# Will this change to a Trainium2 kernel pass its check?

The kernel runs 3 model parts in a row (gemma, jetmoe, whisper) on the 8 cores of one Trainium2 chip. It is written with Tile and Bass and kept as a source tree under src/, which a build step joins into one file. The check builds it, runs it in the instruction-level simulator with the race detector on, and compares the outputs with a reference. The source before the change passes.

## The change

~~~diff
--- a/src/common/stream.py
+++ b/src/common/stream.py
@@ -9,23 +9,24 @@
         self.sems = [tc.alloc_semaphore(f"stream{n}") for n in range(SEMAPHORES)]
     def restart(self):
         self.cursor = 0
-    def room(self, name, shape, dtype, fill=False):
+    def room(self, name, shape, dtype):
         t = self._next(name, shape, dtype)
-        if fill:
-            self.nc.vector.memset(t[:], 0.0)
-        else:
-            self.nc.vector.memset(t[0:1, 0, 0:1], 0.0)
+        self.nc.vector.memset(t[0:1, 0, 0:1], 0.0)
         return t
-    def _next(self, name, shape, dtype):
+    def later(self, name, shape, dtype):
+        at = self._take(shape, dtype)
+        return lambda: self.arena.raw(name, shape, dtype, at)
+    def _take(self, shape, dtype):
         need = width(dtype)
         for n in shape[1:]:
             need *= n
         need = (need + 63) // 64 * 64
         if self.cursor + need > self.size:
             self.cursor = 0
-        t = self.arena.raw(name, shape, dtype, self.base + self.cursor)
         self.cursor += need
-        return t
+        return self.base + self.cursor - need
+    def _next(self, name, shape, dtype):
+        return self.arena.raw(name, shape, dtype, self._take(shape, dtype))
     def load(self, name, shape, dtype, *sources):
         t = self._next(name, shape, dtype)
         sem = self.sems[self.turn % len(self.sems)]
--- a/src/jetmoe/combine.py
+++ b/src/jetmoe/combine.py
@@ -1,12 +1,12 @@
+from src.common.kernel import ALU
 from src.common.order import mm
-from src.jetmoe.config import D, SHARED_TILES, SLOT_TILES
+from src.jetmoe.config import BOTH, D
 def tile(k, i, slots, y, hsT, sd, send):
     at = slice(i * 128, i * 128 + 128)
     for n in range(0, D, 512):
         ps = k.acc([128, 512])
-        pairs = [(hsT[m][0:w, at], sd[m][0:w, n : n + 512]) for m, (_, w) in enumerate(SHARED_TILES)]
-        pairs += [(slots.back[m][0:w, i, :], y[m][0:w, n : n + 512]) for m, (_, w) in enumerate(SLOT_TILES)]
-        k.matmuls(ps[:], pairs)
-        k.evac(send[:, n : n + 512], ps[:])
-        yield mm(4, 512)
+        cut = slice(n, n + 512)
+        k.matmuls(ps[:], [(hsT[0][:, at], sd[:, cut]), (slots.back[:, i, :], y[0][:, cut]), (hsT[1][0:BOTH, at], y[1][0:BOTH, cut])])
+        k.nc.vector.tensor_tensor(send[:, cut], ps[:], send[:, cut], ALU.add)
+        yield mm(3, 512)
 
--- a/src/jetmoe/config.py
+++ b/src/jetmoe/config.py
@@ -5,10 +5,12 @@
 INNER = 2816
 FT = INNER // 128
 SHARED = 176
-SHARED_TILES = ((0, 128), (128, SHARED - 128))
+TOKENS = 512
 CAP = 160
+REST = CAP - 128
+BOTH = REST + SHARED - 128
 BLOCK = 384
-SLOT_TILES = ((0, 128), (128, CAP - 128))
+SLOT_TILES = ((0, 128), (128, REST))
 EPS = 1e-5
 CUTS = [(PARTS, 0, 128), (PARTS - 16, 128, WIDTH)]
 ALL8 = ("core_a", "core_b", "hbm")
--- a/src/jetmoe/gates.py
+++ b/src/jetmoe/gates.py
@@ -1,6 +1,6 @@
-from src.common.arena import BF16, F32
+from src.common.arena import BF16, F32, I32
 from src.common.kernel import ALU
-from src.jetmoe.config import CAP, SLOT_TILES, TT
+from src.jetmoe.config import CAP, TOKENS, TT
 class Slots:
     def __init__(self, k):
         self.g = k.place("m_small", [128, TT], BF16)
@@ -8,33 +8,35 @@
     def make(self, k):
         nc, c, g = k.nc, k.consts, self.g
         small = lambda dtype, at: k.place("m_small", [128, TT], dtype, at=at)
-        m, one, scan, pos = (small(F32, 32 * n) for n in (1, 2, 3, 4))
+        m, one, scan, self.pos = (small(F32, 32 * n) for n in (1, 2, 3, 4))
         nc.vector.tensor_scalar(m[:], g[:], 0.0, None, ALU.not_equal)
         nc.vector.memset(one[:], 1.0)
         nc.vector.tensor_tensor_scan(scan[:], one[:], m[:], 0.0, ALU.mult, ALU.add)
-        own, before = small(BF16, 160), small(BF16, 192)
+        own, before, all_ = small(BF16, 160), small(BF16, 192), small(BF16, 224)
         nc.vector.tensor_copy(own[:], m[:])
         nc.vector.tensor_tensor(before[:], scan[:], m[:], ALU.subtract)
+        nc.vector.tensor_copy(all_[:], scan[:])
         tri = k.place("m_tri", [128, 2, 128], BF16)
         nc.vector.tensor_scalar(tri[:, 0, :], c.ramp[:, 0:128], c.row[:, 0:1], None, ALU.is_ge)
         nc.vector.memset(tri[:, 1, :], 1.0)
         ps = k.tr([128, 8], F32)
         nc.tensor.matmul(ps[:, 0:TT], tri[:, 0, :], own[:], start=True, stop=False)
         nc.tensor.matmul(ps[:, 0:TT], tri[:, 1, :], before[:], start=False, stop=True)
-        nc.vector.tensor_tensor(pos[:], ps[:, 0:TT], m[:], ALU.mult)
-        nc.vector.tensor_scalar_add(pos[:], pos[:], -1.0)
+        nc.tensor.matmul(ps[:, TT : TT + 1], tri[:, 1, :], all_[:, TT - 1 : TT], start=True, stop=True)
+        nc.vector.tensor_tensor(self.pos[:], ps[:, 0:TT], m[:], ALU.mult)
+        nc.vector.tensor_scalar_add(self.pos[:], self.pos[:], -1.0)
+        count = k.place("m_small", [128, 1], I32, at=256)
+        nc.vector.tensor_copy(count[:], ps[:, TT : TT + 1])
+        self.count = nc.values_load(count[0:1, 0:1], min_val=0, max_val=TOKENS)
         wide = [128, TT, CAP]
         self.pick = k.place("m_pick", wide, BF16)
         nc.vector.tensor_tensor(
-            self.pick[:], c.ramp[:, 0:CAP].unsqueeze(1).broadcast_to(wide), pos[:].unsqueeze(2).broadcast_to(wide), ALU.is_equal)
-        scaled = k.place("m_scaled", wide, BF16)
-        nc.vector.tensor_tensor(scaled[:], self.pick[:], g[:].unsqueeze(2).broadcast_to(wide), ALU.mult)
-        self.back = []
-        for n, (at, w) in enumerate(SLOT_TILES):
-            ps = k.tr([128, TT, 128])
-            for i in range(TT):
-                nc.tensor.transpose(ps[0:w, i, :], scaled[:, i, at : at + w], c.ident[:])
-            b = k.place(f"m_back{n}", [128, TT, 128], BF16)
-            k.evac(b[0:w], ps[0:w])
-            self.back.append(b)
+            self.pick[:], c.ramp[:, 0:CAP].unsqueeze(1).broadcast_to(wide), self.pos[:].unsqueeze(2).broadcast_to(wide), ALU.is_equal)
+        self.scaled = k.place("m_scaled", wide, BF16)
+        nc.vector.tensor_tensor(self.scaled[:], self.pick[:], g[:].unsqueeze(2).broadcast_to(wide), ALU.mult)
+        ps = k.tr([128, TT, 128])
+        for i in range(TT):
+            nc.tensor.transpose(ps[:, i, :], self.scaled[:, i, 0:128], c.ident[:])
+        self.back = k.place("m_back", [128, TT, 128], BF16)
+        k.evac(self.back[:], ps[:])
 
--- a/src/jetmoe/layer.py
+++ b/src/jetmoe/layer.py
@@ -2,15 +2,15 @@
 from src.common.arena import BF16
 from src.common.kernel import ALU
 from src.common.order import Event
-from src.jetmoe import combine, dispatch, experts, gates, shared
-from src.jetmoe.config import BLOCKS, CAP, CUTS, D, EPS, FT, KT, PARTS, SHARED_TILES, TT, WIDTH
+from src.jetmoe import combine, dispatch, experts, overflow, shared
+from src.jetmoe.config import BLOCKS, CAP, CUTS, D, EPS, FT, KT, PARTS, TT, WIDTH
 SCATTERED, GATHERED = 8000, 6000
 class JetMoe:
     def __init__(self, k, gemma):
         self.k, self.gemma = k, gemma
         self.h_all = k.place("m_h_all", [128, TT, 2304], BF16)
-        self.send = [k.place("send", [128, D], BF16, at=4608 * (i % 2)) for i in range(TT)]
-        self.recv = [k.place("recv", [128, D], BF16, at=4608 * i) for i in range(TT)]
+        self.send = [k.place("m_send", [128, D], BF16, at=4096 * i) for i in range(TT)]
+        self.recv = [k.place("m_recv", [128, D], BF16, at=4096 * i) for i in range(TT)]
         self.hsT = [k.place(f"m_hsT{m}", [128, 512], BF16) for m in range(2)]
         self.y1 = k.place("g_own", [PARTS, TT, WIDTH], BF16)
         self.ready = [Event() for _ in range(TT)]
@@ -47,7 +47,7 @@
             hT = yield from shared.turned(k, self.h_all, i, self.gain)
             if hs is not None:
                 yield from shared.back(k, hs, i - 1, self.hsT)
-            hs = yield from shared.product(k, hT, i, self.w)
+            hs = yield from shared.product(k, hT, i, self.w, self.slots)
         yield 0, 800
         yield from shared.back(k, hs, TT - 1, self.hsT)
         k.line.fire(self.shared, 0)
@@ -60,6 +60,10 @@
         yield self.ready[TT - 1]
         yield from dispatch.taken(k, self.h_all, self.slots, self.gain, hgT)
         yield self.shared
+        for send in self.send:
+            k.nc.gpsimd.memset(send[:], 0.0)
+        overflow.add(k, self.slots, self.h_all, self.gain, self.send)
+        shared.load_rest(k, y[1])
         yield from experts.hidden(k, hgT, self.blocks, hid)
         yield from experts.shrink(k, hid, self.down, yT, y)
         exchange = round3()
--- /dev/null
+++ b/src/jetmoe/overflow.py
@@ -0,0 +1,57 @@
+from src.common.arena import BF16, F32
+from src.common.kernel import ACT, ALU
+from src.jetmoe.config import CAP, D, FT, KT, TOKENS, TT
+PASS = 128
+PASSES = -(-(TOKENS - CAP) // PASS)
+def add(k, slots, h_all, gain, send):
+    with k.tc.If(slots.count > CAP):
+        pos = k.place("o_pos", [128, TT], F32)
+        k.nc.vector.tensor_scalar_add(pos[:], slots.pos[:], -float(CAP))
+        with k.tc.For_i(0, PASSES):
+            one_pass(k, slots, pos, h_all, gain, send)
+            k.nc.vector.tensor_scalar_add(pos[:], pos[:], -float(PASS))
+def one_pass(k, slots, pos, h_all, gain, send):
+    nc, c = k.nc, k.consts
+    wide = [128, TT, PASS]
+    pick, scaled, back = (k.place("o_pick", wide, BF16, at=1024 * n) for n in range(3))
+    nc.vector.tensor_tensor(
+        pick[:], c.ramp[:, 0:PASS].unsqueeze(1).broadcast_to(wide), pos[:].unsqueeze(2).broadcast_to(wide), ALU.is_equal)
+    nc.vector.tensor_tensor(scaled[:], pick[:], slots.g[:].unsqueeze(2).broadcast_to(wide), ALU.mult)
+    ps = k.tr([128, TT, 128])
+    for i in range(TT):
+        nc.tensor.transpose(ps[:, i, :], scaled[:, i, :], c.ident[:])
+    nc.vector.tensor_copy(back[:], ps[:])
+    hgT = k.place("o_hgT", [128, KT, PASS], BF16)
+    for kt in range(KT):
+        ps = k.fold([128, PASS])
+        k.matmuls(ps[:], ((h_all[:, i, kt * 128 : kt * 128 + 128], pick[:, i, :]) for i in range(TT)))
+        nc.vector.tensor_scalar(hgT[:, kt, :], ps[:], gain[:, kt : kt + 1], None, ALU.mult)
+    sums = [k.acc([128, 4, PASS]) for _ in range(4)]
+    for f in range(FT):
+        w = [k.place("o_w", [128, KT, 128], BF16, at=4096 * n) for n in range(2)]
+        for t, name in zip(w, ("gate", "up")):
+            src = k.ins[f"jetmoe_w_{name}"][0].rearrange("(k p) f -> p k f", p=128)
+            nc.sync.dma_start(out=t[:], in_=src[:, :, f * 128 : f * 128 + 128])
+        down = k.place("o_w", [128, D], BF16, at=8192)
+        nc.sync.dma_start(out=down[:], in_=k.ins["jetmoe_w_down"][0][f * 128 : f * 128 + 128, :])
+        ps = k.fold([128, 2, PASS])
+        for n, t in enumerate(w):
+            k.matmuls(ps[:, n, :], ((t[:, kt, :], hgT[:, kt, :]) for kt in range(KT)))
+        act, hid = k.place("o_act", [128, PASS], F32), k.place("o_hid", [128, PASS], BF16)
+        nc.scalar.activation(act[:], ps[:, 0, :], ACT.Silu)
+        nc.vector.tensor_tensor(hid[:], act[:], ps[:, 1, :], ALU.mult)
+        for n in range(KT):
+            nc.tensor.matmul(sums[n // 4][:, n % 4, :], down[:, n * 128 : n * 128 + 128], hid[:], start=f == 0, stop=f == FT - 1, skip_group_check=True)
+    yT, y = k.place("o_w", [128, KT, PASS], BF16), k.place("o_w", [128, D], BF16, at=4096)
+    for n in range(4):
+        nc.vector.tensor_copy(yT[:, 4 * n : 4 * n + 4, :], sums[n][:])
+        ps = k.tr([128, 4, 128])
+        for j in range(4):
+            nc.tensor.transpose(ps[:, j, :], yT[:, 4 * n + j, :], c.ident[:])
+        nc.vector.tensor_copy(y[:, n * 512 : n * 512 + 512], ps[:].rearrange("p j d -> p (j d)"))
+    for i in range(TT):
+        for n in range(0, D, 512):
+            ps = k.acc([128, 512])
+            k.matmuls(ps[:], [(back[:, i, :], y[:, n : n + 512])])
+            nc.vector.tensor_tensor(send[i][:, n : n + 512], ps[:], send[i][:, n : n + 512], ALU.add)
+
--- a/src/jetmoe/shared.py
+++ b/src/jetmoe/shared.py
@@ -1,13 +1,15 @@
 from src.common.arena import BF16, F32
 from src.common.kernel import ACT, ALU
 from src.common.order import mm
-from src.jetmoe.config import D, KT, SHARED, SHARED_TILES
+from src.jetmoe.config import BOTH, CAP, D, KT, REST, SHARED
 def load(k):
     half = lambda n: lambda t: t[:, :, n, :]
     w = [(half(n), k.ins[f"jetmoe_w_{name}"].rearrange("(k p) f -> p k f", p=128)) for n, name in enumerate(("sg", "su"))]
     return k.stream.load("s_gu", [128, KT, 2, SHARED], BF16, *w)
 def load_down(k):
-    return [k.stream.load("s_sd", [n, D], BF16, k.ins["jetmoe_w_sd"][at : at + n, :]) for at, n in SHARED_TILES]
+    return k.stream.load("s_sd", [128, D], BF16, k.ins["jetmoe_w_sd"][0:128, :])
+def load_rest(k, y):
+    k.nc.sync.dma_start(out=y[REST:BOTH, :], in_=k.ins["jetmoe_w_sd"][128:SHARED, :])
 def turned(k, h_all, i, gain):
     hT = k.place("m_hT", [128, KT, 128], BF16, at=4096 * (i % 2))
     for a in range(0, KT, 8):
@@ -17,20 +19,22 @@
         k.nc.vector.tensor_tensor(hT[:, a : a + 8, :], ps[:], gain[:, a : a + 8].unsqueeze(2).broadcast_to([128, 8, 128]), ALU.mult)
         yield mm(8, 128)
     return hT
-def product(k, hT, i, w):
+def product(k, hT, i, w, slots):
     nc = k.nc
     ps = k.acc([128, 2, SHARED])
     k.matmuls(ps[:].rearrange("p n f -> p (n f)"), ((hT[:, kt, :], w[:, kt].rearrange("p n f -> p (n f)")) for kt in range(KT)))
     t = k.place("m_silu", [128, SHARED], F32, at=704 * (i % 2))
     nc.scalar.activation(t[:], ps[:, 0, :], ACT.Silu)
-    hs = k.place("m_hs", [128, SHARED], BF16, at=352 * (i % 2))
-    nc.vector.tensor_tensor(hs[:], t[:], ps[:, 1, :], ALU.mult)
+    hs = k.place("m_hs", [128, 128 + BOTH], BF16, at=416 * (i % 2))
+    nc.vector.tensor_tensor(hs[:, 0:128], t[:, 0:128], ps[:, 1, 0:128], ALU.mult)
+    nc.vector.tensor_tensor(hs[:, CAP : 128 + BOTH], t[:, 128:SHARED], ps[:, 1, 128:SHARED], ALU.mult)
+    nc.vector.tensor_copy(hs[:, 128:CAP], slots.scaled[:, i, 128:CAP])
     yield mm(KT, 2 * SHARED)
     return hs
 def back(k, hs, i, hsT):
     ps = k.tr([128, 2, 128])
-    for m, (at, n) in enumerate(SHARED_TILES):
-        k.nc.tensor.transpose(ps[0:n, m, :], hs[:, at : at + n], k.consts.ident[:])
+    for m, n in enumerate((128, BOTH)):
+        k.nc.tensor.transpose(ps[0:n, m, :], hs[:, m * 128 : m * 128 + n], k.consts.ident[:])
         k.evac(hsT[m][0:n, i * 128 : (i + 1) * 128], ps[0:n, m, :])
     yield 150
 
--- a/src/plan.py
+++ b/src/plan.py
@@ -7,18 +7,19 @@
     ("g_own", 3072), ("g_x1", 6144), ("g_y0", 3072), ("g_gain", 1536), ("g_row", 256), ("g_h", 1536), ("g_shard", 1152), ("row_junk", 768), ("row_sum", 1536),
     ("g_stat", 32),
 )
-SLOTS = (("m_small", 512), ("m_pick", 1280), ("m_back0", 1024), ("m_back1", 1024), ("m_hsT0", 1024), ("m_hsT1", 1024))
+SLOTS = (("m_small", 512), ("m_pick", 1280), ("m_scaled", 1280), ("m_back", 1024), ("m_hsT0", 1024), ("m_hsT1", 1024))
 ATTENTION = (
     ("g_qT", 2048), ("g_kT", 2048), ("g_v", 2048), ("g_mixT", 2048), ("cosT", 2048), ("sinT", 2048), ("cos_in", 1024), ("sin_in", 1024),
     ("g_rot", 4096), ("g_th", 3072), ("g_p", 3072), ("g_pT", 1536), ("g_cs", 1024), ("g_soft", 128),
 )
-FFN = (("g_hid", 9216), ("g_gelu", 4096), ("gap", 8320), ("m_tri", 512), ("m_scaled", 1280), ("m_hs", 704), ("m_silu", 1408))
-EXPERT = (("m_hgT", 5120), ("m_hidT", 7040), ("m_y", 8192), ("m_act", 1280))
+FFN = (("g_hid", 9216), ("g_gelu", 4096), ("gap", 8320), ("m_tri", 512), ("m_hs", 832), ("m_silu", 1408))
+EXPERT = (("m_hgT", 5120), ("m_hidT", 7040), ("m_y", 8192), ("m_act", 1280), ("w_x", 4608))
+OVERFLOW = (("o_w", 12288), ("o_pick", 3072), ("o_hgT", 4096), ("o_act", 512), ("o_hid", 256), ("o_pos", 32))
 WHISPER = (
-    ("w_x", 1536), ("w_hT", 1920), ("w_qT", 576), ("w_kT", 576), ("w_v", 640), ("w_sc", 1920), ("w_p", 3072), ("w_pT", 2304), ("w_mix", 640),
+    ("w_hT", 1920), ("w_qT", 576), ("w_kT", 576), ("w_v", 640), ("w_sc", 1920), ("w_p", 3072), ("w_pT", 2304), ("w_mix", 640),
     ("w_mixT", 576), ("w_part", 2560), ("w_hid", 960), ("w_small", 512), ("w_st", 64), ("w_tail", 192), ("w_mask", 384),
 )
-TRAFFIC = (("w_h", 3 * 3072), ("w_recv", 3 * 2560), ("w_every", 512))
+TRAFFIC = (("w_h", 2 * 3072), ("w_recv", 3 * 2560), ("w_every", 512))
 def stack(spans, base, items):
     for name, size in items:
         spans[name] = (base, size)
@@ -30,13 +31,16 @@
     for items in (CONSTS, ROWS, SLOTS, (("w_ckT", 4608), ("w_cv", 3840), ("send", 9216), ("recv", 18432))):
         at = stack(s, at, items)
     regions = (
-        ((("g_hT", 18432),), (("m_h_all", 18432),), TRAFFIC),
+        ((("g_hT", 18432),), (("m_h_all", 18432),), (("m_recv", 16384),), TRAFFIC),
         (ATTENTION, FFN, EXPERT, WHISPER, (("c_tmp", 1024), ("c_tmp2", 32))),
     )
     for region in regions:
         at = max(stack(s, at, items) for items in region)
     s["c_mask"] = (s["m_hsT0"][0], 1536)
     s["vec_rows"] = (s["send"][0], 256)
+    s["m_send"] = (s["send"][0], 16384)
+    s["w_h0"] = (s["g_x1"][0], 3072)
+    stack(s, s["m_hidT"][0], OVERFLOW)
     s["m_hT"], s["m_yT"] = (s["m_y"][0], 8192), (s["m_hgT"][0], 5120)
     s["every_y1"] = (s["send"][0], 9216 + 18432)
     s["g_junk"] = (s["send"][0] + 4608, 4608)
--- a/src/schedule.py
+++ b/src/schedule.py
@@ -35,8 +35,14 @@
         moe = JetMoe(k, gemma)
         moe.load()
         whisper.load()
-        every = k.stream.room("every", [128, 8, 4, WIDTH], BF16, fill=True)
+        every = k.stream.later("every", [128, 8, 4, WIDTH], BF16)
         rounds = k.exchange
+        def filled_with_zeros(t):
+            for r in range(8):
+                k.nc.gpsimd.memset(t[:, r], 0.0)
+            y0_room.append(t)
+            return t
+        y0_room = []
         def main():
             gemma.prepare()
             yield from gemma.attend(rounds.open([*gemma.recv[0:4], gemma.hT], 8), whisper.memory.turn())
@@ -48,7 +54,7 @@
             second = rounds.open([*gemma.recv[4:8], moe.h_all], 8)
             k.line.spawn(moe.share(), rank=8)
             yield from gemma.outer(second, moe.take_over(second))
-            yield from moe.main(lambda: rounds.open([*moe.recv, whisper.h_all[0], every], 6))
+            yield from moe.main(lambda: rounds.open([*moe.recv, whisper.h_all[0], filled_with_zeros(every())], 6))
             yield moe.finished[0]
             yield from whisper.main(rounds.current, moe.y1[0:64, 0, :], handed, last_round, crossing)
         every_y1, filled = [], Event()
@@ -61,7 +67,7 @@
             k.line.fire(filled, 0)
         def handed():
             k.line.spawn(room_for_y1(), rank=4)
-            k.line.spawn(collected(k, rounds.current, gemma.rows.y0, every, outs[0]), rank=4, delay=5000)
+            k.line.spawn(collected(k, rounds.current, gemma.rows.y0, y0_room[0], outs[0]), rank=4, delay=5000)
         def last_round():
             yield filled
             rounds.open([*whisper.buffers, *every_y1], SENDS + 1)
--- a/src/whisper/layer.py
+++ b/src/whisper/layer.py
@@ -9,7 +9,7 @@
         self.k = k
         self.memory = memory.Memory(k)
         self.remembered = Event()
-        self.h_all = [k.place("w_h", [128, BLOCKS * WIDTH], BF16, at=3072 * i) for i in range(3)]
+        self.h_all = [k.place("w_h0", [128, BLOCKS * WIDTH], BF16), *(k.place("w_h", [128, BLOCKS * WIDTH], BF16, at=3072 * i) for i in range(2))]
         self.recv = [k.place("w_recv", [128, D], BF16, at=2560 * i) for i in range(3)]
         self.every = k.place("w_every", [128, 8, 16], F32)
         self.buffers = [*self.h_all, *self.recv, self.every]
@@ -50,7 +50,7 @@
         k, c = self.k, self.cols
         nc = k.nc
         mask = selfattn.mask(k)
-        xs = [k.place("g_x1", [128, WIDTH], F32, at=1536 * i)[0:PARTS, :] for i in range(4)]
+        xs = [k.place("w_x", [128, WIDTH], F32, at=1536 * (i % 3))[0:PARTS, :] for i in range(4)]
         st = [k.place("g_row", [128, 8], F32, at=32 * i) for i in range(3)]
         nc.vector.memset(xs[0], 0.0)
         for p, a, b in CUTS:
~~~

## Review

The diff moves memory in src/plan.py, delays the tile "every", and adds an If and For_i path in overflow.py. Which files make up src/, so that both sides of each moved tile can be opened?

~~~text
$ wc -l src/*
    1 src/NAME
  206 src/build.py
   35 src/common/arena.py
   33 src/common/consts.py
   45 src/common/exchange.py
   46 src/common/kernel.py
    6 src/common/norms.py
   42 src/common/order.py
   55 src/common/rows.py
   49 src/common/stream.py
   44 src/gemma/attention.py
   19 src/gemma/config.py
   39 src/gemma/ffn.py
   47 src/gemma/front.py
   97 src/gemma/layer.py
   42 src/gemma/qkv.py
   38 src/gemma/stages.py
   11 src/jetmoe/combine.py
   23 src/jetmoe/config.py
   12 src/jetmoe/dispatch.py
   46 src/jetmoe/experts.py
   39 src/jetmoe/gates.py
   77 src/jetmoe/layer.py
   35 src/jetmoe/shared.py
    8 src/main.py
   44 src/plan.py
   74 src/schedule.py
   28 src/whisper/config.py
   80 src/whisper/cross.py
   16 src/whisper/ffn.py
   78 src/whisper/layer.py
   39 src/whisper/memory.py
   61 src/whisper/selfattn.py
   58 src/whisper/steps.py
   34 src/whisper/vectors.py
 1607 total
~~~

The list shows 35 files, with src/common/arena.py at 35 lines, but not how tiles are placed. How does src/common/arena.py turn a span into a tile, and does a tile placed on used bytes wait for the earlier one?

~~~text
$ cat -n src/common/arena.py | sed -n '1,35p'
1	import concourse.bass as bass
2	from concourse import mybir
3	F32 = mybir.dt.float32
4	BF16 = mybir.dt.bfloat16
5	I32 = mybir.dt.int32
6	KB = 1024
7	SBUF_BYTES = 206 * KB
8	BANK = 2 * KB
9	def width(dtype):
10	    return 2 if dtype == BF16 else 4
11	class Arena:
12	    def __init__(self, tc, stack, spans):
13	        self.tc, self.spans = tc, spans
14	        self.pool = stack.enter_context(tc.tile_pool(name="arena", bufs=1))
15	        self.banks = stack.enter_context(tc.tile_pool(name="banks", bufs=1, space=bass.MemoryType.PSUM))
16	        self.turn = {}
17	        self.count = 0
18	    def place(self, name, shape, dtype, at=0):
19	        offset, size = self.spans[name]
20	        need = width(dtype)
21	        for n in shape[1:]:
22	            need *= n
23	        assert at + need <= size, f"{name}: {at} + {need} > {size}"
24	        assert offset + size <= SBUF_BYTES, f"{name} ends at {offset + size}"
25	        return self.raw(name, shape, dtype, offset + at)
26	    def raw(self, name, shape, dtype, offset):
27	        self.count += 1
28	        full = [128, *shape[1:]]
29	        t = self.pool.tile(full, dtype, name=f"{name}_{self.count}", offset=offset)
30	        return t
31	    def bank(self, ring, shape, dtype=F32):
32	        i = self.turn.get(ring, 0)
33	        self.turn[ring] = i + 1
34	        self.count += 1
35	        return self.banks.tile([128, *shape[1:]], dtype, name=f"ps{self.count}", offset=ring[i % len(ring)] * BANK)
~~~

src/common/arena.py shows that tiles are made with pool.tile at fixed offsets (line 29) and banks in rings (line 35), but not whether an overlap waits. src/schedule.py opens rounds over lists of buffers. What does opening a round in src/common/exchange.py do to its buffers, and which semaphores does it use?

~~~text
$ cat -n src/common/exchange.py | sed -n '1,45p'
1	from concourse import mybir
2	from concourse.replica_groups import get_cc_xor_peer_info
3	Pool = mybir.EngineType.Pool
4	ALL = [list(range(8))]
5	SCATTER = "R (S a) d -> S (R a) d"
6	GATHER = "R p f -> S p R f"
7	GATHER_ROWS = "R (b a) n -> S (R a) (b n)"
8	class Round:
9	    def __init__(self, tc, cc):
10	        self.tc, self.cc, self.free = tc, cc, list(cc.sems)
11	    def _send(self, out, in_, **pattern):
12	        sem = self.free.pop(0)
13	        n = self.cc.remote_dma_broadcast_einops(out, in_, remote_sem=sem, **pattern)
14	        return lambda: self.cc.wait_inc(sem, n, acquire=[out])
15	    def scatter(self, recv, send):
16	        return self._send(recv, send, rearrange=SCATTER, sizes={"S": 8})
17	    def gather(self, every, mine):
18	        return self._send(every, mine, repeat=GATHER)
19	    def gather_rows(self, every, mine, blocks):
20	        return self._send(every, mine, repeat=GATHER_ROWS, sizes={"b": blocks})
21	    def to_first(self, every, mine):
22	        sem = self.free.pop(0)
23	        for arm in self.tc.SwitchCoreId([Pool]):
24	            rank = arm.logical % 8
25	            peers = {r: get_cc_xor_peer_info(arm.logical, rank ^ r, node_id_4=arm.node_id_4) for r in range(8) if r != rank}
26	            if rank:
27	                to = peers[0]
28	                self.cc.remote_dma(
29	                    every[:, rank], mine, remote_sem=sem, pid=to.peer_pid, routing_id=to.peer_routing_id, dma_engine_mask=to.peer_dma_mask)
30	            else:
31	                self.cc.wait_entry_barrier(synchronizes=[every])
32	                self.cc.wait_inc(sem, sum(p.peer_dma_mask.bit_count() for p in peers.values()), acquire=[every])
33	class Exchange:
34	    def __init__(self, tc):
35	        self.tc, self.context = tc, None
36	    def open(self, outs, sends):
37	        self.close()
38	        self.context = self.tc.collective(replica_groups=ALL, shared_outs=[t[:, :] if len(t.shape) == 2 else t[:] for t in outs], sems=sends)
39	        self.current = Round(self.tc, self.context.__enter__())
40	        return self.current
41	    def close(self):
42	        if self.context:
43	            assert not self.current.free, f"{len(self.current.free)} sends of the round are missing"
44	            self.context.__exit__(None, None, None)
45	            self.context = None
~~~

src/common/exchange.py shows that a round hands its tiles to tc.collective as shared_outs (line 38) and that senders pop semaphores from a list. In src/jetmoe/layer.py, where are h_all, send and recv last read and first written around round3()?

~~~text
$ cat -n src/jetmoe/layer.py | sed -n '1,77p'
1	from src.common import rows
2	from src.common.arena import BF16
3	from src.common.kernel import ALU
4	from src.common.order import Event
5	from src.jetmoe import combine, dispatch, experts, gates, shared
6	from src.jetmoe.config import BLOCKS, CAP, CUTS, D, EPS, FT, KT, PARTS, SHARED_TILES, TT, WIDTH
7	SCATTERED, GATHERED = 8000, 6000
8	class JetMoe:
9	    def __init__(self, k, gemma):
10	        self.k, self.gemma = k, gemma
11	        self.h_all = k.place("m_h_all", [128, TT, 2304], BF16)
12	        self.send = [k.place("send", [128, D], BF16, at=4608 * (i % 2)) for i in range(TT)]
13	        self.recv = [k.place("recv", [128, D], BF16, at=4608 * i) for i in range(TT)]
14	        self.hsT = [k.place(f"m_hsT{m}", [128, 512], BF16) for m in range(2)]
15	        self.y1 = k.place("g_own", [PARTS, TT, WIDTH], BF16)
16	        self.ready = [Event() for _ in range(TT)]
17	        self.finished = [Event() for _ in range(TT)]
18	        self.shared = Event()
19	    @property
20	    def gain(self):
21	        return self.gemma.cols[:, 36:54]
22	    def load(self):
23	        k = self.k
24	        self.w = shared.load(k)
25	        self.blocks, self.down = experts.load(k)
26	        k.stream.restart()
27	        self.sd = shared.load_down(k)
28	    def take_over(self, round2):
29	        k, g = self.k, self.gemma
30	        def stage(i, landed, recv):
31	            landed()
32	            k.line.hold(8)
33	            yield from g.rows.last(i, recv)
34	            x = g.rows.y0[0:PARTS, i, :]
35	            h = k.place("g_h", [128, WIDTH], BF16, at=768 * (i % 2))
36	            yield from rows.rms(k, h[0:PARTS, :], x, g.rows.st[4 + i], CUTS, D, EPS)
37	            arrived = round2.gather_rows(self.h_all[:, i, :], h[0:PARTS, :], BLOCKS)
38	            k.line.hold()
39	            yield 100, GATHERED
40	            arrived()
41	            k.line.fire(self.ready[i], 0)
42	        return stage
43	    def share(self):
44	        k, hs = self.k, None
45	        for i in range(TT):
46	            yield self.ready[i]
47	            hT = yield from shared.turned(k, self.h_all, i, self.gain)
48	            if hs is not None:
49	                yield from shared.back(k, hs, i - 1, self.hsT)
50	            hs = yield from shared.product(k, hT, i, self.w)
51	        yield 0, 800
52	        yield from shared.back(k, hs, TT - 1, self.hsT)
53	        k.line.fire(self.shared, 0)
54	    def main(self, round3):
55	        k = self.k
56	        hgT = k.place("m_hgT", [128, KT, CAP], BF16)
57	        hid = k.place("m_hidT", [128, FT, CAP], BF16)
58	        yT = k.place("m_yT", [128, KT, CAP], BF16)
59	        y = [k.place("m_y", [128, D], BF16, at=4096 * m) for m in range(2)]
60	        yield self.ready[TT - 1]
61	        yield from dispatch.taken(k, self.h_all, self.slots, self.gain, hgT)
62	        yield self.shared
63	        yield from experts.hidden(k, hgT, self.blocks, hid)
64	        yield from experts.shrink(k, hid, self.down, yT, y)
65	        exchange = round3()
66	        for i in range(TT):
67	            yield from combine.tile(k, i, self.slots, y, self.hsT, self.sd, self.send[i])
68	            landed = exchange.scatter(self.recv[i][:], self.send[i][:])
69	            k.line.spawn(self.finish(i, landed), rank=1 if i == 0 else 4, delay=SCATTERED)
70	    def finish(self, i, landed):
71	        k = self.k
72	        landed()
73	        ps = k.fold([128, WIDTH])[0:PARTS, :]
74	        rows.fold(k, ps, self.recv[i], BLOCKS, WIDTH, D)
75	        k.nc.vector.tensor_tensor(self.y1[0:PARTS, i, :], ps, self.gemma.rows.y0[0:PARTS, i, :], ALU.add)
76	        yield 800
77	        k.line.fire(self.finished[i], 0)
~~~

src/jetmoe/layer.py shows h_all, send and recv placed in the constructor (lines 11-13), round3 opened after experts.shrink (line 65), and send written per tile by combine (line 67). A rule for manual offsets may stand in a page of the docs. Which lines of docs/ name pool.tile, tc.If, For_i or tc.collective?

~~~text
$ grep -rnE 'pool\.tile\(|tc\.If|For_i|tc\.collective|values_load' docs
(library or docs, not printed)
~~~

The grep pointed to docs/trainium-docs/programming-models/02-tile.md lines 48-135. What does that page say of offset tiles and control flow?

~~~text
$ cat -n docs/trainium-docs/programming-models/02-tile.md | sed -n '46,122p'
(library or docs, not printed)
~~~

02-tile.md lines 48-64 say that Tile delays the first write of an offset tile until overlapping tiles written before it are no longer used, but that the build deadlocks if an If uses a tile written ahead of it and also writes a second tile overlapping the first. Hazards now open: tile lifetimes across the If, send and w_h0 inside open rounds, the ring place of every, and acc banks. Where in lib/ does the collective stand?

~~~text
$ grep -rnE 'def (values_load|If|For_i|manual_schedule|collective)\(' lib/concourse
(library or docs, not printed)
~~~

The search pointed to lib/concourse/tile.py line 2266 for the collective. What lifetime does the collective give its shared_outs, so that a memset of send on bytes of round 2's buffers before round 3 opens can be judged?

~~~text
$ cat -n lib/concourse/tile.py | sed -n '2266,2345p'
(library or docs, not printed)
~~~

lib/concourse/tile.py line 2324 starts the allocation that signals a barrier at opening, and lines 2266-2345 did not yet show when shared_outs are given back. What do lines 2346-2425 say of those outs and of the waits at opening?

~~~text
$ cat -n lib/concourse/tile.py | sed -n '2346,2425p'
(library or docs, not printed)
~~~

lib/concourse/tile.py lines 2346-2375 say that, except on HBM pairs, the opening barrier's first step carries the shared outs, and that the body's first operation waits for the last step. Who else places tiles on g_x1, send and recv in src/, and which loads and rooms fill the ring, in what order?

~~~text
$ grep -rnE 'stream\.|g_x1|g_junk|"send"|"recv"' src
src/jetmoe/experts.py:11:            gate_up.append(k.stream.load(f"m_{name}", [128, KT, w], BF16, src))
src/jetmoe/experts.py:15:        down.append(k.stream.load("m_down", [128, FT, w], BF16, src))
src/jetmoe/layer.py:12:        self.send = [k.place("send", [128, D], BF16, at=4608 * (i % 2)) for i in range(TT)]
src/jetmoe/layer.py:13:        self.recv = [k.place("recv", [128, D], BF16, at=4608 * i) for i in range(TT)]
src/jetmoe/layer.py:26:        k.stream.restart()
src/jetmoe/shared.py:8:    return k.stream.load("s_gu", [128, KT, 2, SHARED], BF16, *w)
src/jetmoe/shared.py:10:    return [k.stream.load("s_sd", [n, D], BF16, k.ins["jetmoe_w_sd"][at : at + n, :]) for at, n in SHARED_TILES]
src/whisper/selfattn.py:7:    w = {n: k.stream.load(f"w_{n}", [128, KT, MINE], BF16, k.ins[f"whisper_w_{n}"].rearrange("(k p) f -> p k f", p=128)) for n in "qkv"}
src/whisper/selfattn.py:9:    o = k.stream.load(
src/whisper/cross.py:7:    q = k.stream.load("w_cq", [128, KT, MINE], BF16, k.ins["whisper_w_cq"].rearrange("(k p) f -> p k f", p=128))
src/whisper/cross.py:9:    o = k.stream.load(
src/whisper/layer.py:53:        xs = [k.place("g_x1", [128, WIDTH], F32, at=1536 * i)[0:PARTS, :] for i in range(4)]
src/whisper/ffn.py:5:    up = k.stream.load("w_up", [128, KT, HIDDEN], BF16, k.ins["whisper_w_up"].rearrange("(k p) f -> p k f", p=128))
src/whisper/ffn.py:6:    down = k.stream.load("w_down", [128, FT, D], BF16, k.ins["whisper_w_down"].rearrange("(f p) d -> p f d", p=128))
src/schedule.py:38:        every = k.stream.room("every", [128, 8, 4, WIDTH], BF16, fill=True)
src/gemma/stages.py:9:        self.x1 = place("g_x1", F32, 1536)
src/gemma/layer.py:14:        self.send = [k.place("send", [128, D], BF16, at=4608 * (i % 2)) for i in range(8)]
src/gemma/layer.py:15:        self.recv = [k.place("recv", [128, D], BF16, at=4608 * (i % 4)) for i in range(8)]
src/gemma/front.py:13:        self.x.append(self.k.stream.load("x", [128, D], BF16, self.k.ins["gemma_x"][i * 128 : (i + 1) * 128, :]))
src/gemma/front.py:15:        self.xT = [self.k.stream.room("xT", [128, KT, 256], BF16) for _ in range(2)]
src/gemma/front.py:18:        junk = k.place("g_junk", [128, D], BF16)
src/gemma/ffn.py:19:            pair.append(k.stream.load(f"g_{name}", [128, KT, 384], BF16, src))
src/gemma/ffn.py:24:    blocks = [k.stream.load("g_down", [128, FT, CHUNK], BF16, src[:, :, n : n + CHUNK]) for n in range(0, D, CHUNK)]
src/plan.py:7:    ("g_own", 3072), ("g_x1", 6144), ("g_y0", 3072), ("g_gain", 1536), ("g_row", 256), ("g_h", 1536), ("g_shard", 1152), ("row_junk", 768), ("row_sum", 1536),
src/plan.py:30:    for items in (CONSTS, ROWS, SLOTS, (("w_ckT", 4608), ("w_cv", 3840), ("send", 9216), ("recv", 18432))):
src/plan.py:39:    s["vec_rows"] = (s["send"][0], 256)
src/plan.py:41:    s["every_y1"] = (s["send"][0], 9216 + 18432)
src/plan.py:42:    s["g_junk"] = (s["send"][0] + 4608, 4608)
~~~

The grep shows that s_sd, the whisper loads and then every follow restart() in the ring, and that gemma.recv lies on the recv span; g_x1 is also taken in src/gemma/stages.py line 9. What do lines 1-46 of src/jetmoe/experts.py load and write, and does shrink write y[1] only in rows below 32?

~~~text
$ cat -n src/jetmoe/experts.py | sed -n '1,46p'
1	from src.common.arena import BF16, F32
2	from src.common.kernel import ACT, ALU
3	from src.common.order import mm
4	from src.jetmoe.config import BLOCK, CAP, D, FT, INNER, KT, SLOT_TILES
5	def load(k):
6	    gate_up, down = [], []
7	    for f in range(0, INNER, BLOCK):
8	        w = min(BLOCK, INNER - f)
9	        for name in ("gate", "up"):
10	            src = k.ins[f"jetmoe_w_{name}"][0].rearrange("(k p) f -> p k f", p=128)[:, :, f : f + w]
11	            gate_up.append(k.stream.load(f"m_{name}", [128, KT, w], BF16, src))
12	    for n in range(0, D, BLOCK):
13	        w = min(BLOCK, D - n)
14	        src = k.ins["jetmoe_w_down"][0].rearrange("(f p) d -> p f d", p=128)[:, :, n : n + w]
15	        down.append(k.stream.load("m_down", [128, FT, w], BF16, src))
16	    return [gate_up[n : n + 2] for n in range(0, len(gate_up), 2)], down
17	def hidden(k, hgT, blocks, hid):
18	    nc = k.nc
19	    for f in range(FT):
20	        b, at = divmod(f, 3)
21	        ps = k.acc([128, 2, CAP])
22	        for n, w in enumerate(blocks[b]):
23	            k.matmuls(ps[:, n, :], ((w[:, kt, at * 128 : at * 128 + 128], hgT[:, kt, :]) for kt in range(KT)))
24	        t = k.place("m_act", [128, CAP], F32, at=640 * (f % 2))
25	        nc.scalar.activation(t[:], ps[:, 0, :], ACT.Silu)
26	        nc.vector.tensor_tensor(hid[:, f, :], t[:], ps[:, 1, :], ALU.mult)
27	        yield mm(2 * KT, CAP)
28	def shrink(k, hid, down, yT, y):
29	    nc = k.nc
30	    for n in range(KT):
31	        b, at = divmod(n, 3)
32	        ps = k.acc([128, CAP])
33	        k.matmuls(ps[:], ((down[b][:, f, at * 128 : at * 128 + 128], hid[:, f, :]) for f in range(FT)))
34	        k.evac(yT[:, n, :], ps[:])
35	        yield mm(FT, CAP)
36	        if n % 4 == 1 and n > 4:
37	            yield from rows(k, yT, y, n - 5)
38	    yield 0, 400
39	    yield from rows(k, yT, y, KT - 4)
40	def rows(k, yT, y, n):
41	    for (at, w), out in zip(SLOT_TILES, y):
42	        ps = k.tr([128, 4, 128])
43	        for j in range(4):
44	            k.nc.tensor.transpose(ps[0:w, j, :], yT[:, n + j, at : at + w], k.consts.ident[:])
45	        k.evac(out[0:w, n * 128 : n * 128 + 512], ps[0:w].rearrange("p j d -> p (j d)"))
46	        yield 250
~~~

Lines 40-45 of src/jetmoe/experts.py show y[1] written by evac only in rows 0:w of its slot tile, beside rows 32:80 of load_rest. src/gemma/stages.py line 9 places x1 on g_x1, now w_h0's bytes: where is x1 read last?

~~~text
$ cat -n src/gemma/stages.py | sed -n '1,38p'
1	from src.common import rows
2	from src.common.arena import BF16, F32
3	from src.gemma.config import BLOCKS, D, EPS, PARTS, WIDTH
4	class Rows:
5	    def __init__(self, k):
6	        self.k = k
7	        place = lambda name, dtype, bytes_: [k.place(name, [PARTS, WIDTH], dtype, at=bytes_ * i) for i in range(4)]
8	        self.x, self.y0 = (k.place(n, [PARTS, 4, WIDTH], BF16) for n in ("g_own", "g_y0"))
9	        self.x1 = place("g_x1", F32, 1536)
10	        self.st = [k.place("g_row", [128, 8], F32, at=32 * i) for i in range(8)]
11	        self.gain = {}
12	        for n, name in enumerate(("a2", "m2")):
13	            self.gain[name] = k.place("g_gain", [PARTS, WIDTH], BF16, at=768 * n)
14	    def load(self):
15	        k = self.k
16	        rows.own(k, self.x, k.ins["gemma_x"], BLOCKS, WIDTH)
17	        for name, g in self.gain.items():
18	            rows.spread(k, g, k.ins[f"gemma_g_{name}"], BLOCKS, WIDTH)
19	            k.nc.vector.tensor_scalar_add(g[0:PARTS, :], g[0:PARTS, :], 1.0)
20	    def summed(self, i, recv):
21	        ps = self.k.fold([128, WIDTH])[0:PARTS, :]
22	        rows.fold(self.k, ps, recv, BLOCKS, WIDTH, D)
23	        return ps
24	    def middle(self, i, recv, cols, send):
25	        k = self.k
26	        new = self.x1[i][0:PARTS, :]
27	        y = self.summed(i, recv)
28	        yield from rows.residual(k, new, y, self.x[0:PARTS, i, :], self.gain["a2"][0:PARTS, :], self.st[i], D, EPS)
29	        h = k.place("g_h", [128, WIDTH], BF16, at=768 * (i % 2))
30	        yield from rows.rms(k, h[0:PARTS, :], new, self.st[i], [(PARTS, 0, WIDTH)], D, EPS)
31	        yield 100, 1800
32	        out = k.place("g_shard", [128, 288], BF16, at=576 * (i % 2))
33	        rows.shard(k, out[:], h[0:PARTS, :], cols.rearrange("p (b j) -> p j b", b=BLOCKS), BLOCKS, WIDTH)
34	        send(out[:])
35	    def last(self, i, recv):
36	        y = self.summed(i, recv)
37	        yield from rows.residual(
38	            self.k, self.y0[0:PARTS, i, :], y, self.x1[i][0:PARTS, :], self.gain["m2"][0:PARTS, :], self.st[4 + i], D, EPS)
~~~

Line 38 of src/gemma/stages.py is the last x1 read, in last(), which take_over yields through before ready fires, so x1 is finished before moe.main opens round 3. In src/jetmoe/layer.py each round-2 stage fires its ready event at its end, and share() waits for all of them before self.shared fires. Open: lib's lowering of the If was not read, and input counts are unseen. Does the changed kernel pass its check?

## Verdict

1. The change moves m_recv onto m_h_all and w_h0 onto g_x1, clears every late, and adds an overflow If. Tile orders offset tiles by first write and last use (02-tile.md line 48).
2. x1 is last read in stages.py line 38, before ready fires. The barrier's first signal carries the shared outs (tile.py 2346-2355), so peers write m_recv and w_h0 after the h_all and x1 users.
3. The send memsets follow self.shared, hence all four round-2 stages.
4. After restart, s_sd takes 4096 ring bytes and the whisper loads follow; every comes after them. Whisper sizes were not printed; a wrap is unlikely, since the ring shrinks by 256 bytes (SLOTS 5888 to 6144) and the cursor by 4096.
5. OVERFLOW takes 20256 bytes from m_hidT, and EXPERT has 7040+8192+1280+4608=21120 there. m_hgT lies below; hid and y are written after the If. So the deadlock of 02-tile.md line 63 needs a tile that was not found.
6. y[1] rows 0:32 come from evac, 32:80 from the DMA, matching hsT[1].
7. Open: the lowering of the If with its For_i and its DMAs on SP, and four accumulation groups per bank in the arm. The arm likely does not run, since the old kernel passed with CAP 160. This weighs most; it likely comes out clean.

Forecast: passes.

## The check

~~~text
tile_stack_gemma_jetmoe_whisper.py: 34 modules, 1515 lines
Relative error of output 0 in the simulator: 6.394e-03
Relative error of output 1 in the simulator: 7.468e-03
Relative error of output 2 in the simulator: 9.029e-03
1 passed
~~~

## What the pass rests on

The check passed with relative errors of 6.394e-03, 7.468e-03 and 9.029e-03, so the kernel does pass, without showing why. The If weighed most: y[1] takes bytes 11136 to 15232 above m_hidT (7040+4096, then 4096), o_w ends at 12288 and o_pick lies from 12288 to 15360. Does the build still find an order when load_rest is written before the If?

The order of overflow.add before shared.load_rest in src/jetmoe/layer.py guards the bytes that y[1] shares with o_w and o_pick. With load_rest after the If, the DMA waits until the overflow tiles have had their last use. With load_rest first, y[1] is written before the If and last read by combine after it, while o_w and o_pick are written inside. Their first writes then need the release of y[1], which combine gives only after the If, so the build should refuse the order as a deadlock of tile slots.

~~~diff
--- a/src/jetmoe/layer.py
+++ b/src/jetmoe/layer.py
@@ -62,8 +62,8 @@
         yield self.shared
         for send in self.send:
             k.nc.gpsimd.memset(send[:], 0.0)
+        shared.load_rest(k, y[1])
         overflow.add(k, self.slots, self.h_all, self.gain, self.send)
-        shared.load_rest(k, y[1])
         yield from experts.hidden(k, hgT, self.blocks, hid)
         yield from experts.shrink(k, hid, self.down, yT, y)
         exchange = round3()
~~~

A deadlock at the build is likely: Tile's scheduler should find the first writes of o_pick or o_w inside the If waiting for y[1], whose last reader, the matmul of combine, stands behind the If.

~~~text
tile_stack_gemma_jetmoe_whisper.py: 34 modules, 1515 lines
E   concourse.bass_interp.DeadlockException: Deadlock detected!
E   Tile m_up_116_582 (needed by I-7858, InstRemoteWaitInc from src/common/stream.py:35) is waiting for a slot of tag 'offset=176096 bytes=12288 bufs=1 align_bytes=32' of pool 'arena' (bufs=1); live tiles on the bytes of that tag's free slots: m_gate_109_498.
E   Tile m_gate_117_594 (needed by I-7863, InstRemoteWaitInc from src/common/stream.py:35) is waiting for a slot of tag 'offset=188384 bytes=12288 bufs=1 align_bytes=32' of pool 'arena' (bufs=1); live tiles on the bytes of that tag's free slots: m_gate_109_498, m_up_110_510.
E   Tile m_up_118_606 (needed by I-7868, InstRemoteWaitInc from src/common/stream.py:35) is waiting for a slot of tag 'offset=114656 bytes=12288 bufs=1 align_bytes=32' of pool 'arena' (bufs=1); all of that tag's slots are held by m_gate_111_522.
E   Tile m_gate_119_618 (needed by I-7873, InstRemoteWaitInc from src/common/stream.py:35) is waiting for a slot of tag 'offset=126944 bytes=12288 bufs=1 align_bytes=32' of pool 'arena' (bufs=1); all of that tag's slots are held by m_up_112_534.
E   Tile m_up_120_630 (needed by I-7878, InstRemoteWaitInc from src/common/stream.py:35) is waiting for a slot of tag 'offset=139232 bytes=12288 bufs=1 align_bytes=32' of pool 'arena' (bufs=1); all of that tag's slots are held by m_gate_113_546.
E   Tile m_gate_121_642 (needed by I-7883, InstRemoteWaitInc from src/common/stream.py:35) is waiting for a slot of tag 'offset=151520 bytes=12288 bufs=1 align_bytes=32' of pool 'arena' (bufs=1); all of that tag's slots are held by m_up_114_558.
E   Tile m_up_122_654 (needed by I-7888, InstRemoteWaitInc from src/common/stream.py:35) is waiting for a slot of tag 'offset=163808 bytes=12288 bufs=1 align_bytes=32' of pool 'arena' (bufs=1); all of that tag's slots are held by m_gate_115_570.
E   Tile o_pick_443_3063 (needed by I-3048, BassTileConditionalBlock from src/jetmoe/overflow.py:7) is waiting for a slot of tag 'offset=104800 bytes=1024 bufs=1 align_bytes=32' of pool 'arena' (bufs=1); live tiles on the bytes of that tag's free slots: m_y_399_2729.
E   If the tiles on a line above must be live at the same time, raise bufs= for their tag or give some of them another tag.
E   If tiles on the same bytes must be live at the same time, give one of them other bytes, for example with offset= or a larger ring window.
Core 0 deadlocked waiting for tile slot m_up_116_582 (space=SB, bytes=1572864, tag=Some("offset=176096 bytes=12288 bufs=1 align_bytes=32_arena_95")) in I-7858
Core 0 deadlocked waiting for tile slot m_gate_117_594 (space=SB, bytes=1572864, tag=Some("offset=188384 bytes=12288 bufs=1 align_bytes=32_arena_95")) in I-7863
Core 0 deadlocked waiting for tile slot m_up_118_606 (space=SB, bytes=1572864, tag=Some("offset=114656 bytes=12288 bufs=1 align_bytes=32_arena_95")) in I-7868
Core 0 deadlocked waiting for tile slot m_gate_119_618 (space=SB, bytes=1572864, tag=Some("offset=126944 bytes=12288 bufs=1 align_bytes=32_arena_95")) in I-7873
Core 0 deadlocked waiting for tile slot m_up_120_630 (space=SB, bytes=1572864, tag=Some("offset=139232 bytes=12288 bufs=1 align_bytes=32_arena_95")) in I-7878
Core 0 deadlocked waiting for tile slot m_gate_121_642 (space=SB, bytes=1572864, tag=Some("offset=151520 bytes=12288 bufs=1 align_bytes=32_arena_95")) in I-7883
Core 0 deadlocked waiting for tile slot m_up_122_654 (space=SB, bytes=1572864, tag=Some("offset=163808 bytes=12288 bufs=1 align_bytes=32_arena_95")) in I-7888
Core 0 deadlocked waiting for tile slot o_pick_443_3063 (space=SB, bytes=131072, tag=Some("offset=104800 bytes=1024 bufs=1 align_bytes=32_arena_95")) in I-3048
(cores stuck: [0]; every core's waits and its program are in check.log)
1 failed
~~~

## Why

In src/jetmoe/layer.py, overflow.add stands before shared.load_rest, so y[1] is first written after the If whose tiles o_w and o_pick share its bytes; combine reads y[1] later. By 02-tile.md, an offset tile's first write waits for the last use of overlapping tiles written earlier. With the two lines swapped, Tile's scheduler refused the build: o_pick, needed by the conditional block of overflow.py line 7, waited on a live m_y tile, and m_gate and m_up tiles waited too. The unswapped version passed. The runs do not isolate o_w, the moves of m_recv, w_h0 and w_x, the late placing of every, or the overflow arm's arithmetic.

In these runs, the build failed when a tile written before an If and read after it shared bytes with a tile written inside, and passed when its first write followed the If.

Read before the verdict: src/common/arena.py:1-35, src/common/exchange.py:1-45, src/jetmoe/layer.py:1-77, docs/trainium-docs/programming-models/02-tile.md:46-122, lib/concourse/tile.py:2266-2345, lib/concourse/tile.py:2346-2425, src/jetmoe/experts.py:1-46, src/gemma/stages.py:1-38.
